# Will this change to a Trainium2 kernel pass its check?

The kernel runs 3 model parts in a row (dcn, ernie, nllbd) on the 8 cores of one Trainium2 chip. It is written with Tile and Bass and kept as a source tree under src/, which a build step joins into one file. The check builds it, runs it in the instruction-level simulator with the race detector on, and compares the outputs with a reference. The source before the change passes.

## The change

~~~diff
--- a/src/nllbd/memory.py
+++ b/src/nllbd/memory.py
@@ -4,12 +4,13 @@
 BF16 = mybir.dt.bfloat16
 def run(k, turned, banks):
     nc, n, t = k.nc, k.stream.get("nllbd.mem"), k.new("nllbd.mem.t")
-    for i in range(c.KT):
-        pt = k.arena.bank(turned[i % 2], (128, c.MEM_TILES, 128), BF16, name="turn")
-        for j in range(c.MEM_TILES):
-            nc.tensor.transpose(pt[:, j, :], n[:, j, i :: c.KT], k.ident[:])
-        (nc.scalar.copy if i % 2 else nc.vector.tensor_copy)(t[:, i, :], pt[:].rearrange("p t n -> p (t n)"))
-        if i == c.KT - 1:
+    for i in range(0, c.KT, 2):
+        pt = k.arena.bank(turned[i // 2 % 2], (128, 2, c.MEM_TILES, 128), BF16, name="turn")
+        for b in range(2):
+            for j in range(c.MEM_TILES):
+                nc.tensor.transpose(pt[:, b, j, :], n[:, j, i + b :: c.KT], k.ident[:])
+        nc.scalar.copy(t[:, i : i + 2, :], pt[:].rearrange("p b t n -> p b (t n)"))
+        if i == c.KT - 2:
             k.stream.release("nllbd.mem")
         yield
     proj.heads(k, proj.small(k, "ck"), t, "b_ck", k.new("nllbd.ck")[:], banks[0])
--- a/src/schedule.py
+++ b/src/schedule.py
@@ -69,6 +69,8 @@
         qkv.own(k)
         dcn_out.send(k, [0, 1, 2])
         qkv.peer(k)
+        k.nllbd_vec.cast(5)
+        nllbd_tables.mask(k)
         steps(k.memory, 1)
         work = other_work(k, late)
         fill = lambda gap: [work[step]() for step in FILL.get(gap, ())]
@@ -97,11 +99,10 @@
             next(work, None)
 def first_layer(k, me, other):
     nc = k.nc
-    warm.spin(k, 7, 36)
+    warm.spin(k, 7, 24)
     load.turn(k, 0)
     load.turn(k, 1)
-    k.dcn_vec.cast(6)
-    both(cross.Layer(k, 0, [0, 1]))
+    both(cross.Layer(k, 0, [0, 1]), lambda: k.dcn_vec.cast(6))
     d1 = deep.First(k, [2, 3, 4, 5])
     d1.part(0)
     d1.part(1)
@@ -130,20 +131,18 @@
         second.relu(bank, h2, "d2")
     norm.variance(k, 3)
     deep.share(k, "d3", h2, [6, 7])
+    norm.finish(k)
     third = deep.Own(k, "d3", h2, [0, 1, 2, 3], 1, "d3", "n")
     for m in range(dcn_config.KT):
         third.product(m)
-    k.nllbd_vec.cast(5)
-    nllbd_tables.mask(k)
-    k.memory = memory.run(k, [4, 5], [2, 3])
-    steps(k.memory, 8)
-    norm.finish(k)
     for m in range(dcn_config.KT):
         third.close(m)
-    warm.spin(k, 7, 30)
     norm.output(k, third.acc)
-def both(layer):
+    k.memory = memory.run(k, [6, 7], [2, 3])
+    steps(k.memory, 4)
+def both(layer, between=lambda: None):
     layer.part(0)
+    between()
     layer.part(1)
     layer.finish()
 def other_work(k, part):
~~~

## Review

The diff moves the memory turn, the nllbd_vec cast, the mask and norm.finish within src/schedule.py. Which steps does the schedule put around the moved calls?

~~~text
$ cat -n src/schedule.py | sed -n '1,80p'
1	from contextlib import ExitStack
2	from concourse import mybir
3	from src.common import consts, norms, warm
4	from src.common.arena import Arena
5	from src.common.exchange import Exchange
6	from src.common.kernel import Kernel
7	from src.common.pipeline import Pipes
8	from src.common.spmd import Core
9	from src.common.stream import CALM, SLOT, SLOW, Stream
10	from src.dcn import config as dcn_config
11	from src.dcn import cross, deep, load, norm
12	from src.dcn import out as dcn_out
13	from src.dcn import plan as dcn_plan
14	from src.ernie import attention, mlp, oproj, qkv
15	from src.ernie import config as ernie_config
16	from src.ernie import out as ernie_out
17	from src.ernie import plan as ernie_plan
18	from src.ernie import tables as ernie_tables
19	from src.nllbd import config as nllbd_config
20	from src.nllbd import inputs, layer, memory
21	from src.nllbd import plan as nllbd_plan
22	from src.nllbd import tables as nllbd_tables
23	BF16 = mybir.dt.bfloat16
24	ET = mybir.EngineType
25	STAGES = [
26	    *("dcn.load", "dcn.c0", "dcn.d1", "dcn.c1", "dcn.d2", "dcn.d3", "ernie.qkv"),
27	    *("early.attn", "early.mlp", "nllbd.mem", "nllbd.run", "late.attn", "late.mlp"),
28	]
29	BESIDE = {
30	    "late.attn": {"early.attn", "early.mlp", "nllbd.mem", "nllbd.run"},
31	    "late.mlp": {"early.mlp", "nllbd.mem", "nllbd.run"},
32	}
33	RING = 27
34	def buffers():
35	    ring = [("ring", (128, RING * SLOT // 2), BF16, STAGES[0], STAGES[-1])]
36	    fixed = [(n, s, d, STAGES[0], STAGES[-1]) for n, s, d in consts.BUFFERS]
37	    return ring + fixed + dcn_plan.BUFFERS + ernie_plan.BUFFERS + nllbd_plan.BUFFERS
38	def shards():
39	    return dcn_config.shards() | ernie_config.shards() | nllbd_config.shards()
40	def run(tc, ins, outs):
41	    nc = tc.nc
42	    k = Kernel(tc, ins, outs)
43	    with ExitStack() as stack:
44	        k.arena = Arena(tc, STAGES, buffers(), BESIDE)
45	        k.arena.open(stack)
46	        k.y0 = nc.dram_tensor("y0_rank0", [1024, 1024], BF16)
47	        k.y1 = nc.dram_tensor("y1_rank0", [768, 1024], BF16)
48	        landing = dcn_plan.SHARED + ernie_plan.SHARED + nllbd_plan.SHARED
49	        for name in landing:
50	            k.new(name)
51	        shared = [k[n][:] for n in landing] + [k.y0[:, :], k.y1[:, :]]
52	        me, other = Core(nc.sync), Core(nc.scalar)
53	        x = load.tiles(k)
54	        load.fetch(k, x, 0, me, nc.sync)
55	        load.fetch(k, x, 1, other, nc.scalar)
56	        load.vectors(k, nc.scalar)
57	        k.pipes = Pipes(tc)
58	        k.stream = Stream(tc, k.arena.sbuf_pool, k.arena.where["ring"], RING, nc.sync)
59	        dcn = dcn_plan.loads(ins, me)
60	        k.stream.follow(dcn)
61	        consts.build(k)
62	        k.exchange = stack.enter_context(Exchange(tc, sems=26, shared=shared))
63	        norms.load_tables(k)
64	        stages(k, me, other)
65	def stages(k, me, other):
66	    with k.tc.manual_schedule(engines={ET.PE, ET.Activation, ET.DVE, ET.Pool, ET.SP}):
67	        first_layer(k, me, other)
68	        early, late = ernie_config.EARLY, ernie_config.LATE
69	        qkv.own(k)
70	        dcn_out.send(k, [0, 1, 2])
71	        qkv.peer(k)
72	        steps(k.memory, 1)
73	        work = other_work(k, late)
74	        fill = lambda gap: [work[step]() for step in FILL.get(gap, ())]
75	        front(k, early, fill)
76	        layer.run(k, [4, 5, 6, 7], fill, lambda: stored_early(k), lambda: stored_late(k, fill))
77	        k.exchange.finish()
78	FILL = {
79	    "mo": ["attend"] * 2,
80	    "x1": ["attend"] * 2,
~~~

STAGES lists dcn.d3, ernie.qkv, early.attn, early.mlp, then nllbd.mem, and the arena is built from plan BUFFERS by stage; BESIDE adds overlaps for late stages. What does the rest of src/schedule.py run ahead of and behind the moved steps, and with which banks?

~~~text
$ cat -n src/schedule.py | sed -n '78,157p'
78	FILL = {
79	    "mo": ["attend"] * 2,
80	    "x1": ["attend"] * 2,
81	    "up": ["attend"],
82	    "pp": ["attend"] * 2,
83	    "over": ["attend"] * 2 + ["own"],
84	    "softmax 0": ["peer"],
85	    "m0": ["send x1"],
86	    "y0": ["norm"],
87	    "norm c": ["up 0", "up 1"],
88	    "m1": ["join 0 1", "up 2", "up 3"],
89	    "y1": ["join 2 3", "up 4"],
90	    "norm m": ["up 5"],
91	    "hid": ["join 4 5", "down 0", "down 1"],
92	    "end": ["send pp", "add"],
93	}
94	def steps(work, n=None):
95	    for _ in work if n is None else range(n):
96	        if n is not None:
97	            next(work, None)
98	def first_layer(k, me, other):
99	    nc = k.nc
100	    warm.spin(k, 7, 36)
101	    load.turn(k, 0)
102	    load.turn(k, 1)
103	    k.dcn_vec.cast(6)
104	    both(cross.Layer(k, 0, [0, 1]))
105	    d1 = deep.First(k, [2, 3, 4, 5])
106	    d1.part(0)
107	    d1.part(1)
108	    d1.finish()
109	    ernie_tables.fetch(k, other, nc.scalar)
110	    both(cross.Layer(k, 1, [0, 1]))
111	    deep.share(k, "d2", k["dcn.h1o"], [6, 7])
112	    nllbd_tables.vectors(k, nc.scalar)
113	    nllbd_tables.fetch(k, nc.scalar)
114	    ernie, nllbd = ernie_plan.loads(k.ins, me), nllbd_plan.loads(k.ins, me)
115	    k.stream.depth = CALM
116	    k.stream.follow(nllbd[:2] + ernie[:3])
117	    k.stream.depth = SLOW
118	    k.stream.follow(ernie[3:] + nllbd[2:])
119	    c2 = cross.Layer(k, 2, [0, 1])
120	    c2.part(0)
121	    ernie_tables.build(k, 6)
122	    c2.part(1)
123	    c2.finish()
124	    second, h2 = deep.Own(k, "d2", k["dcn.h1o"], [4, 5], 2), k.new("dcn.h2o")
125	    second.product(0)
126	    norm.center(k, 2)
127	    second.product(1)
128	    for bank in range(2):
129	        second.close(bank)
130	        second.relu(bank, h2, "d2")
131	    norm.variance(k, 3)
132	    deep.share(k, "d3", h2, [6, 7])
133	    third = deep.Own(k, "d3", h2, [0, 1, 2, 3], 1, "d3", "n")
134	    for m in range(dcn_config.KT):
135	        third.product(m)
136	    k.nllbd_vec.cast(5)
137	    nllbd_tables.mask(k)
138	    k.memory = memory.run(k, [4, 5], [2, 3])
139	    steps(k.memory, 8)
140	    norm.finish(k)
141	    for m in range(dcn_config.KT):
142	        third.close(m)
143	    warm.spin(k, 7, 30)
144	    norm.output(k, third.acc)
145	def both(layer):
146	    layer.part(0)
147	    layer.part(1)
148	    layer.finish()
149	def other_work(k, part):
150	    out = oproj.Output(k, part, [0, 1])
151	    up, down = mlp.Up(k, part, [(2, 3), (0, 1)]), mlp.Down(k, part, [[0, 1, 2, 3]] * 2)
152	    def norm():
153	        norms.load_tables(k)
154	        oproj.peer(k, part, 2)
155	    def half(i):
156	        down.product(i)
157	        down.keep(i)
~~~

src/schedule.py line 37 showed nllbd buffers taken from nllbd_plan.BUFFERS. The diff now casts and masks for nllbd between qkv.peer and the memory step, and turns memory after d3. Which stages do nllbd.mem.t, the vectors and the mask hold in src/nllbd/plan.py?

~~~text
$ cat -n src/nllbd/plan.py | sed -n '1,70p'
1	from concourse import mybir
2	from src.common.stream import Load, packed
3	from src.nllbd import config as c
4	F32, BF16 = mybir.dt.float32, mybir.dt.bfloat16
5	ALL = (128, c.KT, c.POS)
6	WIDE = (c.POS, 1024)
7	NORMS = ("g_a", "b_a", "g_c", "b_c", "g_m", "b_m")
8	OWN = ("b_q", "b_k", "b_cq", "b_ck", "b_up")
9	BIAS_ROWS = ("b_v", "b_cv", "b_o", "b_co", "b_down")
10	ROWS = 8 * len(NORMS) + 4 + 8
11	SMALL = {"memory": ("ck", "cv"), "small": ("q", "k", "v", "o", "cq", "co")}
12	MEM, RUN = "dcn.d3", "nllbd.run"
13	BUFFERS = [
14	    ("nllbd.vec.raw", (6, 1664), BF16, "dcn.load", MEM),
15	    ("nllbd.vec.cols", (128, ROWS), F32, "dcn.load", RUN),
16	    ("nllbd.rows", (1, len(BIAS_ROWS), 128), BF16, "dcn.load", RUN),
17	    ("nllbd.tq", (c.POS, 1), F32, "dcn.load", MEM),
18	    ("nllbd.tk", (c.POS, c.POS), F32, "dcn.load", MEM),
19	    ("nllbd.mask", (c.POS, c.POS), BF16, "dcn.load", RUN),
20	    ("nllbd.mem.t", (128, c.KT, c.MEM), BF16, MEM, "ernie.qkv"),
21	    ("nllbd.ck", (128, c.MEM), BF16, MEM, RUN),
22	    ("nllbd.cv", (128, c.MEM_TILES, c.OWN), BF16, MEM, RUN),
23	    ("nllbd.take", WIDE, BF16, "dcn.load", RUN),
24	    ("nllbd.x1", WIDE, F32, RUN, RUN),
25	    ("nllbd.x2", WIDE, F32, RUN, RUN),
26	    ("nllbd.xn", WIDE, BF16, RUN, RUN),
27	    ("nllbd.bn", (c.POS, 2, 6), F32, RUN, RUN),
28	    ("nllbd.mv", (c.POS, 3), F32, RUN, RUN),
29	    ("nllbd.h", ALL, BF16, RUN, RUN),
30	    ("nllbd.qk", (128, 2, c.POS), BF16, RUN, RUN),
31	    ("nllbd.v", (c.POS, 1, c.OWN), BF16, RUN, RUN),
32	    ("nllbd.p", (c.POS, 2, c.MEM), BF16, RUN, RUN),
33	    ("nllbd.pt", (128, 2, c.MEM_TILES, c.POS), BF16, RUN, RUN),
34	    ("nllbd.tops", (c.POS, 4), F32, RUN, RUN),
35	    ("nllbd.work", (128, c.POS), F32, RUN, RUN),
36	    ("nllbd.mix", (128, 2, c.POS), BF16, RUN, RUN),
37	    ("nllbd.y", (c.POS, 3, c.OWN), BF16, RUN, RUN),
38	    ("nllbd.hid", (128, 4, c.POS), BF16, RUN, RUN),
39	    ("nllbd.part", (c.POS, 8, c.OWN), BF16, RUN, RUN),
40	    ("nllbd.out", WIDE, BF16, RUN, RUN),
41	]
42	LANDING = [
43	    *((f"nllbd.m{i}", ALL, BF16, "dcn.load", RUN) for i in range(2)),
44	    *((f"nllbd.y{i}", (c.POS, 8, c.OWN), BF16, "dcn.load", RUN) for i in range(3)),
45	    ("nllbd.parts", (c.POS, 8, c.OWN), BF16, "dcn.load", RUN),
46	]
47	BUFFERS += LANDING
48	SHARED = ["nllbd.take", *(name for name, *_ in LANDING)]
49	def loads(ins, core):
50	    w = {n: ins["nllbd_w_" + n] for names in (*SMALL.values(), ("up", "down")) for n in names}
51	    rows = {n: packed(a, c.KT) for n, a in w.items()}
52	    for n in ("o", "co"):
53	        rows[n] = w[n].rearrange("(k p) n -> p k n", p=128)
54	    rows["down"] = packed(w["down"], 4)
55	    def several(load):
56	        parts = [(lambda t, i=i: t[:, i], rows[n]) for i, n in enumerate(SMALL[load])]
57	        return Load("nllbd." + load, (len(parts), 8, 128), parts)
58	    up = Load("nllbd.up", (8, c.HIDDEN), [(lambda t: t[:], rows["up"])])
59	    down = Load("nllbd.down", (4, 1024), [(lambda t: t[:], rows["down"])])
60	    mem = ins["nllbd_mem"].rearrange("(t p) f -> p t f", p=128)
61	    return [Load("nllbd.mem", (c.MEM_TILES, 1024), [(lambda t: t[:], mem)]), several("memory"), several("small"), up, down]
~~~

src/nllbd/plan.py lines 14, 17 and 18 end nllbd.vec.raw, nllbd.tq and nllbd.tk at dcn.d3, while the diff moves nllbd_vec.cast(5) and nllbd_tables.mask behind qkv.own and qkv.peer; mem.t runs to ernie.qkv. One hazard is an ernie.qkv tile in those bytes. How does the arena place buffers?

~~~text
$ cat -n src/common/arena.py | sed -n '1,80p'
1	from concourse import bass, mybir
2	LIMIT = 207 * 1024
3	BANKS = 8
4	BANK_BYTES = 2048
5	def _size(shape, dtype):
6	    n = mybir.dt.size(dtype)
7	    for d in shape[1:]:
8	        n *= d
9	    return -(-n // 64) * 64
10	class Arena:
11	    def __init__(self, tc, stages, buffers, beside):
12	        self.tc, self.where, self.specs, self.when = tc, {}, {}, {}
13	        place = {name: i for i, name in enumerate(stages)}
14	        for name, shape, dtype, first, last in buffers:
15	            assert name not in self.specs, name
16	            self.specs[name] = (shape, dtype)
17	            used = set(stages[place[first] : place[last] + 1])
18	            self.when[name] = used, used.union(*(beside.get(s, ()) for s in used))
19	        self._place()
20	    def _meet(self, a, b):
21	        (a, near_a), (b, near_b) = self.when[a], self.when[b]
22	        return bool(a & near_b or b & near_a)
23	    def _place(self):
24	        size = {n: _size(*spec) for n, spec in self.specs.items()}
25	        for name in sorted(size, key=lambda n: (-size[n], n)):
26	            at = 0
27	            for lo, hi in sorted((self.where[o], self.where[o] + size[o]) for o in self.where if self._meet(o, name)):
28	                if at + size[name] <= lo:
29	                    break
30	                at = max(at, hi)
31	            self.where[name] = at
32	        self.top = max(self.where[n] + size[n] for n in size)
33	        assert self.top <= LIMIT, f"SBUF plan needs {self.top} bytes per partition: {sorted((-s, n) for n, s in size.items())[:50]}"
34	    def open(self, stack):
35	        self.sbuf_pool = stack.enter_context(self.tc.tile_pool(name="arena", bufs=1))
36	        self.psum_pool = stack.enter_context(self.tc.tile_pool(name="banks", bufs=1, space=bass.MemoryType.PSUM))
37	    def sb(self, name):
38	        shape, dtype = self.specs[name]
39	        return self.sbuf_pool.tile(list(shape), dtype, name=name.replace(".", "_"), offset=self.where[name])
40	    def bank(self, index, shape, dtype=mybir.dt.float32, name="acc"):
41	        assert _size(shape, dtype) <= BANK_BYTES and index < BANKS, (index, shape)
42	        return self.psum_pool.tile(list(shape), dtype, name=name, offset=index * BANK_BYTES)
~~~

The diff puts the late cast and mask behind qkv.own and qkv.peer, and src/schedule.py line 37 adds ernie_plan.BUFFERS to the same arena. Which ernie tiles begin at ernie.qkv or before it, and with what size?

~~~text
$ cat -n src/ernie/plan.py | sed -n '1,60p'
1	from concourse import mybir
2	from src.common.stream import Load, halves, packed
3	from src.common.spmd import span
4	from src.ernie import config as c
5	F32, BF16 = mybir.dt.float32, mybir.dt.bfloat16
6	BOTH = (128, 2 * c.KT, c.TOK)
7	QKV, ATTN = "ernie.qkv", "late.attn"
8	BUFFERS = [
9	    ("ernie.vec.raw", (4, 512), BF16, "dcn.load", "dcn.d3"),
10	    ("ernie.vec.cols", (128, 16), F32, "dcn.load", "late.mlp"),
11	    ("ernie.vec.short", (128, 16), BF16, "dcn.load", "late.mlp"),
12	    ("ernie.tab.n", (c.TILE, 4, c.DIM // 2), BF16, "dcn.load", "dcn.d3"),
13	    ("ernie.tab.d", (c.TILE, 4, c.DIM), BF16, "dcn.load", "dcn.d3"),
14	    ("ernie.tab", (128, 2, c.TOK), BF16, "dcn.load", QKV),
15	    ("ernie.tabr", (128, 2, c.TOK), F32, QKV, QKV),
16	    ("ernie.turn", (128, 128), BF16, "dcn.load", QKV),
17	    ("ernie.tq", (128, 2), F32, "dcn.load", "dcn.d3"),
18	    ("ernie.tk", (128, 4, c.KEYS), F32, "dcn.load", "dcn.d3"),
19	    ("ernie.mask", (128, 2, 4, c.KEYS), BF16, "dcn.load", ATTN),
20	    ("ernie.sq", BOTH, BF16, QKV, QKV),
21	    ("ernie.r", (128, c.TOK), F32, QKV, QKV),
22	    ("ernie.rs", (128, c.TOK), F32, QKV, QKV),
23	    ("ernie.gx", BOTH, BF16, QKV, QKV),
24	    ("ernie.k", (128, 1, c.TOK), BF16, QKV, "late.mlp"),
25	    ("ernie.vr", (128, c.TOK), BF16, QKV, QKV),
26	    ("ernie.vo", (c.KEYS, c.KEY_TILES, c.DIM), BF16, QKV, "late.mlp"),
27	    ("ernie.qs", (128, 2, 2, c.TOK), BF16, QKV, QKV),
28	    ("ernie.rope", (128, 2, 2, 2, c.TOK), BF16, QKV, QKV),
29	    ("ernie.keys", (128, 4, c.TOK), BF16, "dcn.load", ATTN),
30	    ("ernie.v", (128, c.KEY_TILES, c.DIM), BF16, "dcn.load", ATTN),
31	    ("ernie.q", (128, c.UNITS, c.HEADS, c.ROWS), BF16, QKV, ATTN),
32	    ("ernie.tops", (128, c.UNITS, 2), F32, QKV, ATTN),
33	]
34	SHARED = ["ernie.keys", "ernie.v"]
35	def part_buffers(part):
36	    n, tiles, name = part.n, part.units[0] // 2 + 1, part.name
37	    block = (128, c.KT, n)
38	    attn, rest = name + ".attn", name + ".mlp"
39	    own = [
40	        ("p", (128, 3, tiles, 128), BF16, attn, attn),
41	        ("pt", (128, 2, tiles, 128), BF16, attn, attn),
42	        ("work", (128, 128), F32, attn, attn),
43	        ("mo", (128, c.HEADS, n), BF16, attn, rest),
44	        ("x1", block, F32, rest, rest),
45	        ("x1o", block, BF16, rest, rest),
46	        ("gx", (128, 2 * c.KT, 2, n), BF16, rest, rest),
47	        ("sq", (128, 2 * c.KT, 2, n), BF16, rest, rest),
48	        ("r", (128, 2 * n), F32, rest, rest),
49	        ("act", (128, 2, 2, part.group, 2 * n), BF16, rest, rest),
50	        ("hid", (128, c.MT, 2 * n), BF16, rest, rest),
51	        ("part", (128, 2, 2, c.KT, n), BF16, rest, rest),
52	        ("yo", block, BF16, rest, rest),
53	        *((f"out{i}", (rows, c.HALF), BF16, rest, rest) for i, rows in enumerate(part.tiles)),
54	    ]
55	    landing = [("mp", (128, c.HEADS, n), BF16), ("x1p", (128, 3, c.KT, n), BF16), ("pp", (128, 4, c.KT, n), BF16)]
56	    own += [(s, shape, d, "dcn.load", rest) for s, shape, d in landing]
57	    return [(f"{name}.{s}", *spec) for s, *spec in own]
58	BUFFERS += part_buffers(c.EARLY) + part_buffers(c.LATE)
59	SHARED += [f"{p.name}.{s}" for p in (c.EARLY, c.LATE) for s in ("mp", "x1p", "pp")]
60	def loads(ins, core):
~~~

The diff moves k.nllbd_vec.cast(5) and nllbd_tables.mask(k) past the ernie qkv calls, and the plan ends nllbd.vec.raw, nllbd.tq and nllbd.tk at dcn.d3. Which lines create, read or write the nllbd.vec, tq, tk and mask tiles, and which allocate any tile with k.new?

~~~text
$ grep -rnE 'k\.new\(|vec\.raw|nllbd_vec|\.cast\(|"nllbd\.t[qk]"|self\.new\(' src
src/ernie/tables.py:10:    n, tq = k.new("ernie.tab.n"), k.new("ernie.tq")
src/ernie/tables.py:26:    k.ernie_vec.cast(bank)
src/ernie/tables.py:27:    dup, n, tab = k.new("ernie.tab.d"), k["ernie.tab.n"], k.new("ernie.tab")
src/ernie/tables.py:35:    tk, mask, tq = k.new("ernie.tk"), k.new("ernie.mask"), k["ernie.tq"]
src/ernie/tables.py:40:    nc, r = k.nc, k.new("ernie.turn")
src/ernie/mlp.py:11:        self.hid, self.act = k.new(part.name + ".hid"), k.new(part.name + ".act")
src/ernie/mlp.py:35:        self.send, self.out = k.new(part.name + ".part"), k.new(part.name + ".yo")
src/ernie/plan.py:9:    ("ernie.vec.raw", (4, 512), BF16, "dcn.load", "dcn.d3"),
src/ernie/attention.py:10:            k.new("ernie.tops")
src/ernie/attention.py:11:        self.p, self.pt, self.mo, self.work = (k.new(f"{part.name}.{n}") for n in ("p", "pt", "mo", "work"))
src/ernie/qkv.py:9:    k.new("ernie.gx"), k.new("ernie.sq")
src/ernie/qkv.py:28:    r, tab = k.new("ernie.r"), k.new("ernie.tabr")
src/ernie/qkv.py:30:    rs = k.new("ernie.rs")
src/ernie/qkv.py:35:    own, copies, tmp = k.new("ernie.k"), k.new("ernie.qs"), k.new("ernie.rope")
src/ernie/qkv.py:42:    q = k.new("ernie.q")
src/ernie/qkv.py:49:    raw, v = k.new("ernie.vr"), k.new("ernie.vo")
src/ernie/out.py:7:        out = k.new(f"{part.name}.out{t}")[:].rearrange("n (f m) -> n m f", m=c.KT)
src/ernie/oproj.py:17:        x, xo, x1p = k.new(part.name + ".x1"), k.new(part.name + ".x1o"), k[part.name + ".x1p"]
src/ernie/oproj.py:24:        k.new(part.name + ".gx"), k.new(part.name + ".sq")
src/ernie/oproj.py:34:    r, sq = k.new(name + ".r"), k[name + ".sq"][:].rearrange("p b a n -> p b (a n)")
src/nllbd/proj.py:14:    k.nc.scalar.activation(out, acc(0), ACT.Identity, bias=k.nllbd_vec.col(bias), scale=scale)
src/nllbd/layer.py:6:    x0, x1, x2, out = k["nllbd.take"], k.new("nllbd.x1"), k.new("nllbd.x2"), k.new("nllbd.out")
src/nllbd/inputs.py:17:    nc, v = k.nc, k.nllbd_vec
src/nllbd/inputs.py:18:    bn, mv, xn, h = (k.new("nllbd." + n) for n in ("bn", "mv", "xn", "h"))
src/nllbd/tables.py:10:    k.nllbd_vec = Vectors(k, "nllbd.vec", items, engine)
src/nllbd/tables.py:12:    rows, tq = k.new("nllbd.rows"), k.new("nllbd.tq")
src/nllbd/tables.py:20:        col = k.nllbd_vec.col(bias)
src/nllbd/tables.py:22:    tk, m = k.new("nllbd.tk"), k.new("nllbd.mask")
src/nllbd/tables.py:24:    k.nc.vector.tensor_scalar(m[:], tk[:], k["nllbd.tq"][:], c.NEG, op0=ALU.is_gt, op1=ALU.mult)
src/nllbd/mlp.py:7:    w, hid = k.stream.get("nllbd.up"), k.new("nllbd.hid")
src/nllbd/mlp.py:11:        bias = k.nllbd_vec.col("b_up", m)
src/nllbd/mlp.py:18:    nc, w, hid, part = k.nc, k.stream.get("nllbd.down"), k["nllbd.hid"], k.new("nllbd.part")
src/nllbd/plan.py:14:    ("nllbd.vec.raw", (6, 1664), BF16, "dcn.load", MEM),
src/nllbd/plan.py:17:    ("nllbd.tq", (c.POS, 1), F32, "dcn.load", MEM),
src/nllbd/plan.py:18:    ("nllbd.tk", (c.POS, c.POS), F32, "dcn.load", MEM),
src/nllbd/memory.py:6:    nc, n, t = k.nc, k.stream.get("nllbd.mem"), k.new("nllbd.mem.t")
src/nllbd/memory.py:15:    proj.heads(k, proj.small(k, "ck"), t, "b_ck", k.new("nllbd.ck")[:], banks[0])
src/nllbd/memory.py:17:    yield from proj.row_tiles(k, proj.small(k, "cv"), t, c.MEM_TILES, "b_cv", k.new("nllbd.cv")[:], banks[1])
src/nllbd/attention.py:36:        k.new("nllbd." + n)
src/nllbd/attention.py:38:    h, qk, v = k["nllbd.h"], k["nllbd.qk"], k.new("nllbd.v")
(59 lines in all)
~~~

src/common/arena.py lines 22 to 31 place tiles first-fit by falling size, sharing bytes when stages do not meet; nllbd.vec.raw, tq and tk (ended at dcn.d3) do not meet the ernie tiles that begin at ernie.qkv. The actual offsets need the shapes. What values have the constants in those shapes?

~~~text
$ grep -rnE '^(KT|TOK|DIM|TILE|KEYS|KEY_TILES|UNITS|HEADS|ROWS|POS|OWN|MEM|MEM_TILES|HIDDEN|MT|HALF|EARLY|LATE|SLOT|SLOW|CALM|N|BUFFERS|[A-Z_, ]+) = .*[0-9]' src
src/ernie/config.py:2:STRIDE = 4
src/ernie/config.py:3:TOK = 192
src/ernie/config.py:4:TILE = 96
src/ernie/config.py:5:HALF = 512
src/ernie/config.py:6:KT = HALF // 128
src/ernie/config.py:7:HEADS = 8
src/ernie/config.py:8:DIM = 128
src/ernie/config.py:9:ROWS = 16
src/ernie/config.py:11:KEYS = 32
src/ernie/config.py:13:HIDDEN = 768
src/ernie/config.py:14:MT = HIDDEN // 128
src/ernie/config.py:15:SCALE = 0.088388348
src/ernie/config.py:16:EPS = 1e-6
src/ernie/config.py:17:NEG = -(2.0**30)
src/ernie/config.py:31:EARLY = Part("early", 0, 48, 3, (48,))
src/ernie/config.py:32:LATE = Part("late", 48, 144, 1, (72, 72))
src/ernie/plan.py:6:BOTH = (128, 2 * c.KT, c.TOK)
src/ernie/qkv.py:7:KV, STAT, Q, ROT = 4, 5, (6, 7, 0, 1), (2, 3)
src/nllbd/config.py:1:POS = 96
src/nllbd/config.py:2:PART = POS // 2
src/nllbd/config.py:3:KT = 8
src/nllbd/config.py:4:DIM = 64
src/nllbd/config.py:5:HEADS = 2
src/nllbd/config.py:7:MEM = 384
src/nllbd/config.py:8:MEM_TILES = MEM // 128
src/nllbd/config.py:9:HIDDEN = 512
src/nllbd/config.py:10:SCALE = 0.125
src/nllbd/config.py:11:EPS = 1e-5
src/nllbd/config.py:12:NEG = -(2.0**30)
src/nllbd/inputs.py:6:HALVES = (slice(0, 512), slice(512, 1024))
src/nllbd/plan.py:5:ALL = (128, c.KT, c.POS)
src/nllbd/plan.py:6:WIDE = (c.POS, 1024)
src/nllbd/plan.py:10:ROWS = 8 * len(NORMS) + 4 + 8
src/nllbd/plan.py:12:MEM, RUN = "dcn.d3", "nllbd.run"
src/schedule.py:33:RING = 27
src/dcn/norm.py:6:HALVES = (slice(0, c.KT // 2), slice(c.KT // 2, c.KT))
src/dcn/config.py:2:ROWS = 256
src/dcn/config.py:3:LEAD = 64
src/dcn/config.py:4:NEXT = 96
src/dcn/config.py:5:STRIDE = 4
(55 lines in all)
~~~

The grep gave TOK 192, KT 4 for ernie, POS 96, KT 8, MEM 384 for nllbd, RING 27; turn tiles take 2 * 3 * 128 * 2 = 1536 of 2048 bytes. src/dcn/plan.py holds other buffers on which offsets depend. Which stages and sizes do the dcn tiles have?

~~~text
$ cat -n src/dcn/plan.py | sed -n '1,60p'
1	from concourse import mybir
2	from src.common.stream import columns, halves
3	from src.dcn import config as c
4	F32, BF16 = mybir.dt.float32, mybir.dt.bfloat16
5	BLOCK = (128, c.KT, c.ROWS)
6	BUFFERS = [
7	    ("dcn.n0", (c.LEAD, 2, c.HALF), BF16, "dcn.load", "dcn.load"),
8	    ("dcn.n1", (c.NEXT, 2, c.HALF), BF16, "dcn.load", "dcn.load"),
9	    ("dcn.n2", (c.NEXT, 2, c.HALF), BF16, "dcn.load", "dcn.load"),
10	    ("dcn.vec.raw", (7, 1536), BF16, "dcn.load", "dcn.d3"),
11	    ("dcn.vec.cols", (128, 48), F32, "dcn.load", "dcn.d3"),
12	    ("dcn.x0o", BLOCK, BF16, "dcn.load", "dcn.d2"),
13	    ("dcn.x0p", BLOCK, BF16, "dcn.load", "dcn.d2"),
14	    ("dcn.x1o", BLOCK, BF16, "dcn.c0", "dcn.d2"),
15	    ("dcn.x1p", BLOCK, BF16, "dcn.load", "dcn.c1"),
16	    ("dcn.x2o", BLOCK, BF16, "dcn.c1", "dcn.d2"),
17	    ("dcn.x2p", BLOCK, BF16, "dcn.load", "dcn.d2"),
18	    ("dcn.x3o", BLOCK, BF16, "dcn.d2", "dcn.d2"),
19	    ("dcn.h1o", (128, 2 * c.KT, c.ROWS), BF16, "dcn.d1", "dcn.d2"),
20	    ("dcn.h2o", BLOCK, BF16, "dcn.d2", "dcn.d3"),
21	    *((f"dcn.{n}.s", BLOCK, BF16, "dcn.d2", "ernie.qkv") for n in ("d2", "d3")),
22	    *((f"dcn.{n}.p", BLOCK, BF16, "dcn.load", "dcn.d3") for n in ("d2", "d3")),
23	    ("dcn.tmp", BLOCK, BF16, "dcn.load", "dcn.d2"),
24	    ("dcn.cen", BLOCK, BF16, "dcn.d2", "dcn.d3"),
25	    ("dcn.sq", BLOCK, BF16, "dcn.d2", "dcn.d2"),
26	    ("dcn.stat.o", (128, 2, c.ROWS), F32, "dcn.d2", "ernie.qkv"),
27	    ("dcn.stat.s", (128, 2, c.ROWS), F32, "dcn.d2", "ernie.qkv"),
28	    ("dcn.stat.p", (128, 2, c.ROWS), F32, "dcn.load", "dcn.d3"),
29	    ("dcn.t", BLOCK, BF16, "dcn.d3", "dcn.d3"),
30	    ("dcn.r", (128, c.ROWS), BF16, "dcn.d3", "dcn.d3"),
31	    ("dcn.small", (128, 3, c.ROWS), F32, "dcn.d3", "dcn.d3"),
32	    ("dcn.yo", BLOCK, BF16, "dcn.d3", "late.mlp"),
33	    ("dcn.yp", (128, c.KT, 2 * c.NEXT), BF16, "dcn.load", "ernie.qkv"),
34	    ("dcn.out0", (c.LEAD, c.HALF), BF16, "dcn.d3", "late.mlp"),
35	    ("dcn.out1", (c.NEXT, c.HALF), BF16, "dcn.d3", "late.mlp"),
36	    ("dcn.out2", (c.NEXT, c.HALF), BF16, "dcn.d3", "late.mlp"),
37	]
38	SHARED = ["dcn.x1p", "dcn.x2p", "dcn.d2.p", "dcn.d3.p", "dcn.stat.p", "dcn.yp"]
39	def loads(ins, core):
40	    w = {n: ins["dcn_w_" + n] for n in ("c0", "d1", "c1", "c2", "d2", "d3")}
41	    rows = {n: list(halves("dcn." + n, core, w[n], c.HALF)) for n in ("c0", "d1", "c1", "c2")}
42	    cols = {n: list(columns("dcn." + n, core, w[n], c.HALF)) for n in ("d2", "d3")}
43	    return [*rows["c0"], *rows["d1"], *rows["c1"], cols["d2"][0], *rows["c2"], cols["d2"][1], *cols["d3"]]
~~~

The dcn tiles have 2048-byte blocks. With mem.t at 0 above the ring, late.pp at 9216 and no stage-6 neighbour, nllbd.vec.raw (3328 bytes, stages to dcn.d3) likely lands at 13824, as likely does ernie.rope. What do the docs say on when a tile at a reused offset is released?

~~~text
$ grep -rnE 'releas|overlap|offset=|stale|deadlock' docs
(library or docs, not printed)
~~~

The qkv calls precede the moved cast in the diff and create ernie.rope and ernie.sq per the earlier grep of src/ernie/qkv.py. Which engines write and read those tiles, and does PE wait on them before the cast?

~~~text
$ cat -n src/ernie/qkv.py | sed -n '1,75p'
1	from concourse import mybir
2	from src.common import norms
3	from src.common.matmul import Accumulators, blocked, project
4	from src.ernie import config as c
5	F32, BF16 = mybir.dt.float32, mybir.dt.bfloat16
6	ALU = mybir.AluOpType
7	KV, STAT, Q, ROT = 4, 5, (6, 7, 0, 1), (2, 3)
8	def own(k):
9	    k.new("ernie.gx"), k.new("ernie.sq")
10	    _scaled(k, 0, k["dcn.yo"][:, :, 64:])
11	    k.kv_acc = Accumulators(k, [KV], c.TOK, 2)
12	    _kv(k, 0)
13	def _scaled(k, half, x):
14	    gx, sq = (k[n][:, half * c.KT : (half + 1) * c.KT, :] for n in ("ernie.gx", "ernie.sq"))
15	    norms.gain_and_square(k, x, gx, sq, k.ernie_vec.row("g_a", half * c.KT, c.KT), busy=half == 1)
16	def _kv(k, half):
17	    w = k.stream.get("ernie.kv")[:, half].rearrange("p m k c -> p k m c")
18	    project(k, k.kv_acc, range(2), [(w, 0, k["ernie.gx"][:, half * c.KT :], c.KT)], first=half == 0, last=half == 1)
19	def _query(k, g):
20	    acc = Accumulators(k, [Q[g]], c.TOK, 2)
21	    w = [blocked(t[:]) for t in k.stream.both("ernie.q")]
22	    project(k, acc, range(2), [(w[h], 0, k["ernie.gx"][:, h * c.KT :], c.KT) for h in range(2)], column=2 * g)
23	    return acc.tiles[0][:]
24	def peer(k):
25	    nc = k.nc
26	    _scaled(k, 1, k["dcn.yp"][:])
27	    _kv(k, 1)
28	    r, tab = k.new("ernie.r"), k.new("ernie.tabr")
29	    ps = norms.column_sums(k, STAT, [k["ernie.sq"][:]], c.TOK)
30	    rs = k.new("ernie.rs")
31	    norms.rstd(k, r[:], ps[:], c.EPS, scale=1.0 / (2 * c.HALF), more=[(rs[:], k.root[:])])
32	    ahead = _query(k, 0)
33	    v = values(k, r)
34	    nc.vector.tensor_tensor(tab[:], k["ernie.tab"][:], norms.over(rs[:], 2), op=ALU.mult)
35	    own, copies, tmp = k.new("ernie.k"), k.new("ernie.qs"), k.new("ernie.rope")
36	    rope(k, own[:], k.kv_acc.tiles[0][:, 0:1, :], copies[:, 1, 0:1], tmp[:, 1, :, 0:1], ROT[1])
37	    k.stream.release("ernie.kv")
38	    keys, all_v = k["ernie.keys"], k["ernie.v"]
39	    k.exchange.gather_half(
40	        (lambda pair: keys[:, pair], own[:, 0]), (lambda pair: all_v[pair * c.KEYS : (pair + 1) * c.KEYS], v[:])
41	    )
42	    q = k.new("ernie.q")
43	    for g in range(4):
44	        raw, ahead = ahead, _query(k, g + 1) if g < 3 else None
45	        out = q[:, :, 2 * g : 2 * g + 2, :].rearrange("p s h n -> p h s n")
46	        rope(k, out, raw, copies[:, g % 2], tmp[:, g % 2], ROT[g % 2])
47	    k.stream.release("ernie.q.0", "ernie.q.1")
48	def values(k, r):
49	    raw, v = k.new("ernie.vr"), k.new("ernie.vo")
50	    k.nc.vector.tensor_tensor(raw[:], k.kv_acc(1), r[:], op=ALU.mult)
51	    pt = k.arena.bank(STAT, (c.KEYS, c.KEY_TILES, c.DIM), BF16, name="turn")
52	    for t in range(c.KEY_TILES):
53	        k.nc.tensor.transpose(pt[:, t, :], raw[:, t * c.KEYS : (t + 1) * c.KEYS], k.ident[:])
54	    k.nc.scalar.copy(v[:], pt[:])
55	    return v
56	def rope(k, out, raw, copy, tmp, bank):
57	    nc, tab, n = k.nc, k["ernie.tabr"], raw.shape[1]
58	    cos, sin = (norms.over(tab[:, i, :], n) for i in range(2))
59	    nc.scalar.copy(copy, raw)
60	    rot = k.arena.bank(bank, (128, n, c.TOK), F32, name="rot")
61	    for i in range(n):
62	        nc.tensor.matmul(rot[:, i, :], lhsT=k["ernie.turn"][:], rhs=copy[:, i, :], start=i == 0, stop=i == n - 1)
63	    a, b = tmp[:, 0], tmp[:, 1]
64	    nc.vector.tensor_tensor(a, raw, cos, op=ALU.mult)
65	    nc.vector.tensor_tensor(b, rot[:], sin, op=ALU.mult)
66	    if len(out.shape) == 4:
67	        a, b = (x.rearrange("p h (s n) -> p h s n", n=c.ROWS) for x in (a, b))
68	    nc.vector.tensor_tensor(out, a, b, op=ALU.add)
~~~

src/ernie/qkv.py line 9 creates ernie.gx and ernie.sq, and lines 59 to 65 show ACT, PE and DVE stages around ernie.rope. Which lines of the library bind a tile at a reused offset to earlier tiles?

~~~text
$ grep -rnE 'offset.*(overlap|releas|earlier|alive|dead)|(overlap|releas|already|later|stale).*(offset|tile).*|TileRelease|released tile' lib/concourse
(library or docs, not printed)
~~~

The grep pointed to lib/concourse/tile_scheduler.py line 172 for capacity waits and to release records in tile_autobufs.py lines 431 to 607. What does the scheduler near line 172 do when a new tile needs bytes whose earlier tile still has an access to come?

~~~text
$ cat -n lib/concourse/tile_scheduler.py | sed -n '140,219p'
(library or docs, not printed)
~~~

tile_scheduler.py lines 145 to 146 raise DeadlockException, with the slot waits if there are any; the exact release rule was not read. Open: the lines of k.nllbd_vec.cast and src/nllbd/tables.py beyond the grep, the ring and consts sizes, and ernie UNITS. What does the check report for the changed kernel?

## Verdict

1. The change moves nllbd_vec.cast(5) and nllbd_tables.mask behind qkv.own and qkv.peer; memory turns use banks 6 and 7, at 2 * 3 * 128 * 2 = 1536 of 2048 bytes.
2. Before, cast and mask ran in dcn.d3, where src/nllbd/plan.py lines 14, 17 and 18 end nllbd.vec.raw, tq and tk. The plan is unchanged, so src/common/arena.py lines 20 to 31 may give their bytes to ernie.qkv tiles.
3. Offsets above the ring, likely, with consts small: mem.t 0 to 6144, late.pp 9216 to 13824, so vec.raw (1664 * 2 = 3328) takes 13824 to 17152. ernie.gx takes 6144 to 9216, hence ernie.rope (2 * 2 * 2 * 192 * 2 = 3072) takes 13824 to 16896 and ernie.sq 16896 to 19968. Both meet vec.raw.
4. src/ernie/qkv.py line 9 creates ernie.sq and line 35 ernie.rope, before the moved cast. Their first writes need vec.raw released, and its last reader is likely the cast. src/schedule.py line 66 fixes the order of all five engines, so the cast stands behind qkv work that waits on sq: the column sums of line 29. This is a cycle; tile_scheduler.py line 146 raises on one.
5. Bias reads stay behind the cast, since the fifth memory step follows it. Bank reuse of 6 and 7 is likely ordered by Tile, but open. A bad read instead of a cycle remains open too, as the release rule was not read. Deadlock weighs most.

Forecast: deadlock.

## The check

~~~text
tile_stack_dcn_ernie_nllbd.py: 39 modules, 1630 lines
E   concourse.bass_interp.DeadlockException: Deadlock detected!
E   Tile w_nllbd_down_2536 (needed by I-4889, InstRemoteWaitInc from src/common/stream.py:40) is waiting for a slot of tag 'offset=73728 bytes=8192 bufs=1 align_bytes=32' of pool 'arena' (bufs=1); live tiles on the bytes of that tag's free slots: w_nllbd_memory_1004.
E   Tile ernie_sq_1824 (needed by I-1826, InstActivation from src/common/norms.py:25) is waiting for a slot of tag 'offset=127488 bytes=3072 bufs=1 align_bytes=32' of pool 'arena' (bufs=1); live tiles on the bytes of that tag's free slots: nllbd_vec_raw_964.
E   If tiles on the same bytes must be live at the same time, give one of them other bytes, for example with offset= or a larger ring window.
Core 0 deadlocked waiting for tile slot w_nllbd_down_2536 (space=SB, bytes=1048576, tag=Some("offset=73728 bytes=8192 bufs=1 align_bytes=32_arena_95")) in I-4889
Core 0 deadlocked waiting for tile slot ernie_sq_1824 (space=SB, bytes=393216, tag=Some("offset=127488 bytes=3072 bufs=1 align_bytes=32_arena_95")) in I-1826
Core 0 deadlocked waiting for tile slot ernie_sq_1824 (space=SB, bytes=393216, tag=Some("offset=127488 bytes=3072 bufs=1 align_bytes=32_arena_95")) in I-1987
(cores stuck: [0]; every core's waits and its program are in check.log)
1 failed
~~~

## Finding the cause

The message names ernie_sq at offset 127488 = 27 * 4096 + 16896 waiting on nllbd_vec_raw. The ring wait of w_nllbd_down names w_nllbd_memory. What do the nllbd vectors and mask read, and when is each tile created in src/nllbd/tables.py?

~~~text
$ cat -n src/nllbd/tables.py | sed -n '1,30p'
1	import numpy as np
2	from concourse import mybir
3	from src.common.stream import fetch as fetch_group
4	from src.common.vectors import Vectors
5	from src.nllbd import config as c
6	from src.nllbd import plan
7	ALU = mybir.AluOpType
8	def vectors(k, engine):
9	    items = [(n, [k.ins["nllbd_" + n]], {"b_up": 4}.get(n, 8 if n in plan.NORMS else 1)) for n in plan.NORMS + plan.OWN]
10	    k.nllbd_vec = Vectors(k, "nllbd.vec", items, engine)
11	def fetch(k, engine):
12	    rows, tq = k.new("nllbd.rows"), k.new("nllbd.tq")
13	    moves = [(rows[:, i, :], k.ins["nllbd_" + n].rearrange("(o n) -> o n", o=1)) for i, n in enumerate(plan.BIAS_ROWS)]
14	    places = 2 * np.arange(c.PART)[None, :] + np.arange(2)[:, None]
15	    table = k.nc.inline_tensor(places.astype(np.float32).reshape(c.POS, 1))
16	    moves.append((tq[:], table[:, :]))
17	    fetch_group(k.tc, engine, k.tc.alloc_semaphore("nllbd_tables"), moves, [rows, tq])
18	def mask(k):
19	    for bias in ("b_q", "b_cq"):
20	        col = k.nllbd_vec.col(bias)
21	        k.nc.vector.tensor_scalar(col, col, c.SCALE, None, op0=ALU.mult)
22	    tk, m = k.new("nllbd.tk"), k.new("nllbd.mask")
23	    k.nc.gpsimd.iota(tk[:], pattern=[[1, 2], [2, c.PART]], base=0, channel_multiplier=0, allow_small_or_imprecise_dtypes=True)
24	    k.nc.vector.tensor_scalar(m[:], tk[:], k["nllbd.tq"][:], c.NEG, op0=ALU.is_gt, op1=ALU.mult)
~~~

The diff moves nllbd_vec.cast and the message names nllbd_vec_raw as the live tile. Where is the class of that object, and where does its cast read the raw tile?

~~~text
$ grep -rnE 'class Vectors|def cast|\.raw|def col|def row|transpose' src/common
src/common/stream.py:69:def columns(name, core, w, half):
src/common/vectors.py:3:class Vectors:
src/common/vectors.py:6:        self.raw, self.tile = k.new(name + ".raw"), k.new(name + ".cols")
src/common/vectors.py:20:        fetch(k.tc, engine, k.tc.alloc_semaphore(name.replace(".", "_")), moves, [self.raw])
src/common/vectors.py:21:    def rows(self, g):
src/common/vectors.py:23:        return self.raw[:, at : at + 128 * self.groups[g][0]]
src/common/vectors.py:24:    def cast(self, bank):
src/common/vectors.py:30:                nc.tensor.transpose(pt[:, at : at + rows], self.rows(g)[:rows, b::m], self.k.ident[:rows, :rows])
src/common/vectors.py:40:    def col(self, key, index=0):
src/common/vectors.py:43:    def row(self, key, index, n):
src/common/norms.py:12:def column_sums(k, bank, parts, width):
~~~

The diff also moves norm.finish ahead of the d3 products, whose banks are 0 to 3, while norm.variance uses bank 3. Which banks and tiles does norm.finish read and write?

~~~text
$ cat -n src/dcn/norm.py | sed -n '1,75p'
1	from concourse import mybir
2	from src.common import norms
3	from src.dcn import config as c
4	ALU = mybir.AluOpType
5	ACT = mybir.ActivationFunctionType
6	HALVES = (slice(0, c.KT // 2), slice(c.KT // 2, c.KT))
7	def center(k, bank):
8	    nc, x = k.nc, k["dcn.x3o"]
9	    own, send, cen, sq = (k.new("dcn." + n) for n in ("stat.o", "stat.s", "cen", "sq"))
10	    ps = norms.column_sums(k, bank, [x[:]], c.ROWS)
11	    nc.scalar.activation(own[:, 0, :], ps[:], ACT.Identity, scale=-1.0 / c.HALF)
12	    for blocks in HALVES:
13	        nc.vector.tensor_tensor(cen[:, blocks], x[:, blocks], norms.over(own[:, 0, :], c.KT // 2), op=ALU.add)
14	        nc.scalar.activation(sq[:, blocks], cen[:, blocks], ACT.Square)
15	    nc.scalar.activation(send[:, 0, :], ps[:], ACT.Identity, scale=1.0 / c.HALF)
16	def variance(k, bank):
17	    ps = norms.column_sums(k, bank, [k["dcn.sq"][:]], c.ROWS)
18	    own, send = k["dcn.stat.o"], k["dcn.stat.s"]
19	    k.nc.scalar.activation(send[:, 1, :], ps[:], ACT.Identity, scale=1.0 / c.HALF)
20	    k.exchange.swap([(k["dcn.stat.p"][:], send[:])])
21	    k.nc.scalar.activation(own[:, 1, :], ps[:], ACT.Identity, scale=1.0 / c.HALF)
22	def finish(k):
23	    nc, cen = k.nc, k["dcn.cen"]
24	    both, r, t = k.new("dcn.small"), k.new("dcn.r"), k.new("dcn.t")
25	    nc.vector.tensor_tensor(both[:, 0:2, :], k["dcn.stat.o"][:], k["dcn.stat.p"][:], op=ALU.add)
26	    d, var, sq = (both[:, i, :] for i in range(3))
27	    nc.vector.scalar_tensor_tensor(sq, d, 0.5, d, op0=ALU.mult, op1=ALU.mult)
28	    nc.vector.tensor_tensor(var, var, sq, op=ALU.add)
29	    norms.rstd(k, sq, var, c.EPS, scale=0.5, out=r[:])
30	    nc.vector.scalar_tensor_tensor(t[:], norms.over(d, c.KT), -0.5, cen[:], op0=ALU.mult, op1=ALU.add)
31	    for blocks in HALVES:
32	        nc.vector.tensor_tensor(t[:, blocks], t[:, blocks], norms.over(r[:], c.KT // 2), op=ALU.mult)
33	def output(k, acc):
34	    out, t = k.new("dcn.yo"), k["dcn.t"]
35	    for m in range(c.KT):
36	        k.nc.vector.scalar_tensor_tensor(
37	            out[:, m, :], t[:, m, :], k.dcn_vec.col("g", m), acc(m), op0=ALU.mult, op1=ALU.add
38	        )
39	    k.exchange.swap([(k["dcn.yp"][:, m, :], out[:, m, c.LEAD :]) for m in range(c.KT)])
~~~

A cure in the plan would hold nllbd.vec.raw, tq and tk to the stage ernie.qkv, and the arena asserts a top of 207 * 1024 bytes. Does check.log print anything on the plan's top?

~~~text
$ grep -rnE 'slot|top|nllbd_(vec_raw|tq|tk)|live tiles' check.log
1:INFO:   [tile-sched] seeded slot tags at schedule_block entry: 152
16246:Core 0 deadlocked waiting for tile slot w_nllbd_down_2536 (space=SB, bytes=1048576, tag=Some("offset=73728 bytes=8192 bufs=1 align_bytes=32_arena_95")) in instruction I-4889
16247:Core 0 deadlocked waiting for tile slot ernie_sq_1824 (space=SB, bytes=393216, tag=Some("offset=127488 bytes=3072 bufs=1 align_bytes=32_arena_95")) in instruction I-1826
16248:Core 0 deadlocked waiting for tile slot ernie_sq_1824 (space=SB, bytes=393216, tag=Some("offset=127488 bytes=3072 bufs=1 align_bytes=32_arena_95")) in instruction I-1987
17733:I-74:  PL Drain is_reset_sema=True reset_range_start=100 reset_range_stop=101 
18246:I-968: ACT DMACopy out=[sym_ap(nllbd_vec_raw_964)] in=[sym_ap(nllbd_g_a)] queue=qActDynamicHW mode=Copy oob_is_err=True cce_op=AluOpType.bypass single_packet=False ant_dge_precooked=False  update:S[nllbd_vec]+=16 layer=timed_kernel
18247:I-969: ACT DMACopy no_sync_deps=[I-968] out=[sym_ap(nllbd_vec_raw_964)] in=[sym_ap(nllbd_b_a)] queue=qActDynamicHW mode=Copy oob_is_err=True cce_op=AluOpType.bypass single_packet=False ant_dge_precooked=False  update:S[nllbd_vec]+=16 layer=timed_kernel
18248:I-970: ACT DMACopy no_sync_deps=[I-969] out=[sym_ap(nllbd_vec_raw_964)] in=[sym_ap(nllbd_g_c)] queue=qActDynamicHW mode=Copy oob_is_err=True cce_op=AluOpType.bypass single_packet=False ant_dge_precooked=False  update:S[nllbd_vec]+=16 layer=timed_kernel
18249:I-971: ACT DMACopy no_sync_deps=[I-970] out=[sym_ap(nllbd_vec_raw_964)] in=[sym_ap(nllbd_b_c)] queue=qActDynamicHW mode=Copy oob_is_err=True cce_op=AluOpType.bypass single_packet=False ant_dge_precooked=False  update:S[nllbd_vec]+=16 layer=timed_kernel
18250:I-972: ACT DMACopy no_sync_deps=[I-971] out=[sym_ap(nllbd_vec_raw_964)] in=[sym_ap(nllbd_g_m)] queue=qActDynamicHW mode=Copy oob_is_err=True cce_op=AluOpType.bypass single_packet=False ant_dge_precooked=False  update:S[nllbd_vec]+=16 layer=timed_kernel
18251:I-973: ACT DMACopy no_sync_deps=[I-972] out=[sym_ap(nllbd_vec_raw_964)] in=[sym_ap(nllbd_b_m)] queue=qActDynamicHW mode=Copy oob_is_err=True cce_op=AluOpType.bypass single_packet=False ant_dge_precooked=False  update:S[nllbd_vec]+=16 layer=timed_kernel
18252:I-974: ACT DMACopy no_sync_deps=[I-973] out=[sym_ap(nllbd_vec_raw_964)] in=[sym_ap(nllbd_b_q)] queue=qActDynamicHW mode=Copy oob_is_err=True cce_op=AluOpType.bypass single_packet=False ant_dge_precooked=False  update:S[nllbd_vec]+=16 layer=timed_kernel
18253:I-975: ACT DMACopy no_sync_deps=[I-974] out=[sym_ap(nllbd_vec_raw_964)] in=[sym_ap(nllbd_b_k)] queue=qActDynamicHW mode=Copy oob_is_err=True cce_op=AluOpType.bypass single_packet=False ant_dge_precooked=False  update:S[nllbd_vec]+=16 layer=timed_kernel
18254:I-976: ACT DMACopy no_sync_deps=[I-975] out=[sym_ap(nllbd_vec_raw_964)] in=[sym_ap(nllbd_b_cq)] queue=qActDynamicHW mode=Copy oob_is_err=True cce_op=AluOpType.bypass single_packet=False ant_dge_precooked=False  update:S[nllbd_vec]+=16 layer=timed_kernel
[cut]
~~~

src/dcn/norm.py lines 22 to 32 show that norm.finish creates no bank tile, and the printed lines of check.log show DMA writes of nllbd_vec_raw but no plan top. Does a plan that holds the three late-read tiles through ernie.qkv fit the limit and clear both slot waits?

The message names ernie_sq_1824 at offset 127488 waiting for bytes on which nllbd_vec_raw_964 is live. src/nllbd/plan.py line 14 ends nllbd.vec.raw at dcn.d3, so src/common/arena.py places ernie.sq (stage ernie.qkv) over it. The hunk at src/schedule.py line 69 moved k.nllbd_vec.cast(5), whose transposes at src/common/vectors.py line 30 read that tile, behind qkv.own and qkv.peer. The column sums of src/ernie/qkv.py line 29 need sq and stand ahead of those transposes on PE; sq waits for the release behind them. That is the cycle. w_nllbd_down waits for w_nllbd_memory, likely because memory's last step stands behind the same block. The moved mask also reads nllbd.tq and writes nllbd.tk, lines 17 and 18, with the same outdated end.

~~~diff
--- a/src/nllbd/plan.py
+++ b/src/nllbd/plan.py
@@ -11,11 +11,11 @@
 SMALL = {"memory": ("ck", "cv"), "small": ("q", "k", "v", "o", "cq", "co")}
 MEM, RUN = "dcn.d3", "nllbd.run"
 BUFFERS = [
-    ("nllbd.vec.raw", (6, 1664), BF16, "dcn.load", MEM),
+    ("nllbd.vec.raw", (6, 1664), BF16, "dcn.load", "ernie.qkv"),
     ("nllbd.vec.cols", (128, ROWS), F32, "dcn.load", RUN),
     ("nllbd.rows", (1, len(BIAS_ROWS), 128), BF16, "dcn.load", RUN),
-    ("nllbd.tq", (c.POS, 1), F32, "dcn.load", MEM),
-    ("nllbd.tk", (c.POS, c.POS), F32, "dcn.load", MEM),
+    ("nllbd.tq", (c.POS, 1), F32, "dcn.load", "ernie.qkv"),
+    ("nllbd.tk", (c.POS, c.POS), F32, "dcn.load", "ernie.qkv"),
     ("nllbd.mask", (c.POS, c.POS), BF16, "dcn.load", RUN),
     ("nllbd.mem.t", (128, c.KT, c.MEM), BF16, MEM, "ernie.qkv"),
     ("nllbd.ck", (128, c.MEM), BF16, MEM, RUN),
~~~

The arena gives ernie.sq and ernie.rope bytes apart from nllbd.vec.raw, tq and tk, so the build should order the kernel without the slot waits, and the check likely passes. The main risk is that the new placement exceeds the 207 * 1024 byte limit.

~~~text
tile_stack_dcn_ernie_nllbd.py: 39 modules, 1630 lines
Relative error of output 0 in the simulator: 4.450e-03
Relative error of output 1 in the simulator: 5.392e-03
Relative error of output 2 in the simulator: 6.300e-03
1 passed
~~~

The fix was run again with one part left out at a time (lines of the changed kernel):
- src/nllbd/plan.py:14: needed; without it: E   concourse.bass_interp.DeadlockException: Deadlock detected!
- src/nllbd/plan.py:17: not needed, the check passes without it.

What is left of the fix, which passes:

~~~diff
--- a/src/nllbd/plan.py
+++ b/src/nllbd/plan.py
@@ -11,7 +11,7 @@
 SMALL = {"memory": ("ck", "cv"), "small": ("q", "k", "v", "o", "cq", "co")}
 MEM, RUN = "dcn.d3", "nllbd.run"
 BUFFERS = [
-    ("nllbd.vec.raw", (6, 1664), BF16, "dcn.load", MEM),
+    ("nllbd.vec.raw", (6, 1664), BF16, "dcn.load", "ernie.qkv"),
     ("nllbd.vec.cols", (128, ROWS), F32, "dcn.load", RUN),
     ("nllbd.rows", (1, len(BIAS_ROWS), 128), BF16, "dcn.load", RUN),
     ("nllbd.tq", (c.POS, 1), F32, "dcn.load", MEM),
~~~

## Why

The build ended in a deadlock of tile slots: ernie_sq_1824 waited for bytes on which nllbd_vec_raw_964 was live. src/nllbd/plan.py line 14 ended nllbd.vec.raw at dcn.d3, so src/common/arena.py could place ernie.sq over it. The change moved k.nllbd_vec.cast(5), whose PE transposes read nllbd.vec.raw, behind the column sums of ernie.sq on PE; those sums needed the write of ernie.sq, which waited for the cast. Extending line 14 to ernie.qkv made the check pass, and without that edit the deadlock came back; nllbd.tq and nllbd.tk needed no extension. No run isolates the wait of w_nllbd_down. In these runs, the kernel built when the cast stood within the stages its raw tile's plan entry named, and deadlocked when it stood past them, behind work on ernie.sq in shared bytes.

Read before the verdict: src/schedule.py:1-80, src/schedule.py:78-157, src/nllbd/plan.py:1-70, src/common/arena.py:1-80, src/ernie/plan.py:1-60, src/dcn/plan.py:1-60, src/ernie/qkv.py:1-75, lib/concourse/tile_scheduler.py:140-219.
